# Will this change to a Trainium2 kernel pass its check?

The kernel runs 3 model parts in a row (pythia1b, helium, granmoe) on the 8 cores of one Trainium2 chip. It is written with Tile and Bass and kept as a source tree under src/, which a build step joins into one file. The check builds it, runs it in the instruction-level simulator with the race detector on, and compares the outputs with a reference. The source before the change passes.

## The change

~~~diff
--- a/src/granmoe/plan.py
+++ b/src/granmoe/plan.py
@@ -12,7 +12,7 @@
         self.angle_row = a("tail", 4992, "g_angle_row", [1, 64], BF, (0, 6))
         self.w_o = a("mlp", 36864, "g_w_o", [P, 1024], BF, (8, 10))
         self.keys = [a("hm", 3072 * j, f"g_keys{j}", [P, 24, 64], BF, (8, 9)) for j in range(3)]
-        self.v = [a("early", 32768 + 3072 * j, f"g_v{j}", [P, 24, 64], BF, (9, 10)) for j in range(3)]
+        self.v = [a("early", 20608 + 3072 * j, f"g_v{j}", [P, 24, 64], BF, (9, 10)) for j in range(3)]
         self.kt = a("early", 0, "g_kt", [P, PAIRS, KEYS], BF, (9, 10))
         self.y1 = a("small", 0, "g_y1", [P, K, ROWS], BF, (0, 11))
         self.sq = a("early", 14720, "g_sq", [P, K, ROWS], BF, (10, 10))
--- a/src/pythia1b/plan.py
+++ b/src/pythia1b/plan.py
@@ -48,7 +48,7 @@
         self.y = [a("late", 6144 + 3072 * j, f"y{j}", [P, 8, HALF], BF, (0, 10)) for j in range(2)]
         self.own = [[a("small", 6144 + 768 * (1 - h) + 384 * j, f"own{h}{j}", [P, HALF], BF, (5, 11)) for j in range(2)] for h in range(2)]
         self.seen = a("const", 1824, "seen", [1, 16], BF, (0, 1))
-        self.acc = [a("early", 24576, "acc0", [P, 4, HALF], F32, (10, 10)), a("early", 56320, "acc1", [P, 4, HALF], F32, (6, 6))]
+        self.acc = [a("early", 29824, "acc0", [P, 4, HALF], F32, (10, 10)), a("early", 56320, "acc1", [P, 4, HALF], F32, (6, 6))]
         self.rows = [[a("mlp", 16384 + 4096 * j, f"rows0{j}", [Q, 2, 8, P], BF, (10, 11)) for j in range(2)], a("small", 8448, "rows1", [Q, 2, 1, 256], BF, (6, 11))]
         self.late_rows = k.nc.dram_tensor("late_rows", [Q, 2, 8, 256], BF)
 
--- a/src/schedule.py
+++ b/src/schedule.py
@@ -51,7 +51,7 @@
 def attention_and_late_rows(k):
     p = k.py
     with Section(k) as s:
-        k.stream.run(s, helium_load.gate_up(k, 0))
+        k.stream.run(s, helium_load.gate_up(k, 0) + granmoe_load.projections(k) + helium_load.gate_up(k, 1))
         rest = scores.emit(k, s)
         up.tiles(k, s, LATE, (0,))
         project.turn_values(k, s)
@@ -84,7 +84,6 @@
         up.tiles(k, s, EARLY, (1, 2))
         fold.tile_on_dve(k, s, LATE, 1)
         up.tiles(k, s, EARLY, (3, 4))
-        k.stream.run(s, granmoe_load.projections(k))
     for j in range(2):
         k.x.gather_tiles(p.y[j][:], p.own[LATE][j][:])
 def helium(k):
@@ -92,8 +91,6 @@
     with Section(k) as s:
         last = [(f, *up.product(k, s, EARLY, f)) for f in (5, 6, 7)]
         up.finish(k, s, EARLY, *last[0])
-        wait(k.nc.sync, k.mark["hid", EARLY, 5])
-        k.stream.run(s, helium_load.gate_up(k, 1))
         gains = helium_norm.gains(k, s, 0)
         for one in last[1:]:
             up.finish(k, s, EARLY, *one)
@@ -106,15 +103,13 @@
         for f, made in enumerate(first):
             gate.finish(k, s, f, *made, root)
         gate.tiles(k, s, (3,), root)
+        k.stream.run(s, helium_load.down(k) + granmoe_load.output(k) + granmoe_load.cache(k, "k"))
     rows.send(k, p.late_rows, p.rows[LATE])
     with Section(k) as s:
         gate.tiles(k, s, (4, 5, 6), root)
         keys.pad(k, s)
-        k.stream.run(s, helium_load.down(k))
-        k.stream.run(s, granmoe_load.output(k))
-        k.stream.run(s, granmoe_load.cache(k, "k"))
+        k.stream.run(s, granmoe_load.cache(k, "v"))
     with Section(k) as s:
-        k.stream.run(s, granmoe_load.cache(k, "v"))
         helium_down.tiles(k, s, range(8))
     k.x.scatter_parts(k.he.recv[0][:], k.he.part[0][:])
     with Section(k) as s:
~~~

## Review

The diff moves acc0 in "early" to 29824, granmoe v to 20608, and several stream loads to earlier sections of src/schedule.py. This read opens src/schedule.py around those hunks: in what order do sections, stream runs and their waits stand before the change?

~~~text
$ cat -n src/schedule.py | sed -n '1,80p'
1	from src.common import rows, setup, warm
2	from src.common.exchange import Exchange
3	from src.common.kernel import Kernel
4	from src.common.names import ACT, ENG
5	from src.common.order import Section, wait
6	from src.granmoe import keys, load as granmoe_load, mix as granmoe_mix, norm as granmoe_norm, output, project as granmoe_project
7	from src.granmoe import rotation, scores as granmoe_scores
8	from src.granmoe.plan import Plan as GranmoePlan
9	from src.helium import down as helium_down, fold as helium_fold, gate, load as helium_load, norm as helium_norm
10	from src.helium.config import LAST
11	from src.helium.plan import Plan as HeliumPlan
12	from src.pythia1b import down, fold, load, mix, norm, project, scores, tables, up
13	from src.pythia1b.config import EARLY, LATE
14	from src.pythia1b.plan import Plan as PythiaPlan
15	EVEN, ODD = range(0, 16, 2), range(1, 16, 2)
16	def run(tc, ins, outs):
17	    k = Kernel(tc, ins, outs)
18	    setup.place(k)
19	    k.py, k.he, k.gr = PythiaPlan(k), HeliumPlan(k), GranmoePlan(k)
20	    targets = [*k.py.recv[LATE], *k.py.recv[EARLY], *k.py.y, k.gr.y1, *k.he.recv, k.gr.recv, k.he.rows, *k.py.rows[EARLY]]
21	    with tc.manual_schedule():
22	        setup.early(k)
23	        first_loads(k)
24	        k.x = Exchange(k, [t[:] for t in targets] + [k.py.late_rows[:, :, :, :]], 17)
25	        first_rows(k)
26	        attention_and_late_rows(k)
27	        late_exchange(k)
28	        helium(k)
29	        granmoe(k)
30	        ends(k)
31	        k.x.close()
32	    k.arena.close()
33	def first_loads(k):
34	    with Section(k) as s:
35	        load.rows(k, s)
36	        k.nc.scalar.preload_act_table(ACT.Sqrt)
37	        k.stream.batch(s, k.small[5], load.angles(k) + granmoe_load.angles(k), k.nc.scalar)
38	        k.stream.batch(s, k.small[0], k.vectors[0].loads(), k.nc.sync)
39	        k.stream.batch(s, k.small[1], k.vectors[1].loads(), k.nc.sync)
40	        wait(k.nc.gpsimd, k.mark["x", 2])
41	        s.frees(k.pool.up(k.nc.gpsimd.memset(k.py.seen[:], 0.0)), k.py.seen)
42	def first_rows(k):
43	    load.own_columns(k)
44	    with Section(k) as s:
45	        for name, marks in zip(("w_k", "w_q", "w_v"), (k.stream.run(s, w) for w in load.projections(k))):
46	            for i, mark in enumerate(marks):
47	                k.mark[name, i] = mark
48	        k.stream.run(s, load.weights(k))
49	        vectors, more = norm.emit(k, s)
50	        project.emit(k, s, vectors, more)
51	def attention_and_late_rows(k):
52	    p = k.py
53	    with Section(k) as s:
54	        k.stream.run(s, helium_load.gate_up(k, 0))
55	        rest = scores.emit(k, s)
56	        up.tiles(k, s, LATE, (0,))
57	        project.turn_values(k, s)
58	        for one in rest:
59	            scores.divide(k, s, *one)
60	        up.tiles(k, s, LATE, (1, 2))
61	        mix.turn(k, s, LATE)
62	        up.tiles(k, s, LATE, (3,))
63	        mix.values(k, s, LATE)
64	        up.tiles(k, s, LATE, (4,))
65	        mix.turn(k, s, EARLY)
66	        up.tiles(k, s, LATE, (5,))
67	        mix.values(k, s, EARLY)
68	        up.tiles(k, s, LATE, (6, 7))
69	        s.frees(k.mark["scores"], p.q, p.k)
70	    with Section(k) as s:
71	        tables.residual(k, s)
72	        rotation.spread(k, s)
73	    rotation.emit(k)
74	    for j, which in enumerate((EVEN, ODD)):
75	        with Section(k) as s:
76	            down.tiles(k, s, LATE, which)
77	        k.x.scatter_parts(p.recv[LATE][j][:], p.part[LATE][j][:])
78	def late_exchange(k):
79	    p = k.py
80	    with Section(k) as s:
~~~

The lines show gate_up(k, 0) at line 54 in the first attention section, and the change joins granmoe projections and gate_up(k, 1) there. This read continues src/schedule.py: which sections, waits and sends stand between the old and the new places of the loads?

~~~text
$ cat -n src/schedule.py | sed -n '78,157p'
78	def late_exchange(k):
79	    p = k.py
80	    with Section(k) as s:
81	        up.tiles(k, s, EARLY, (0,))
82	        wait(k.nc.vector, k.mark["hid", EARLY, 0])
83	        fold.tile_on_dve(k, s, LATE, 0)
84	        up.tiles(k, s, EARLY, (1, 2))
85	        fold.tile_on_dve(k, s, LATE, 1)
86	        up.tiles(k, s, EARLY, (3, 4))
87	        k.stream.run(s, granmoe_load.projections(k))
88	    for j in range(2):
89	        k.x.gather_tiles(p.y[j][:], p.own[LATE][j][:])
90	def helium(k):
91	    p = k.py
92	    with Section(k) as s:
93	        last = [(f, *up.product(k, s, EARLY, f)) for f in (5, 6, 7)]
94	        up.finish(k, s, EARLY, *last[0])
95	        wait(k.nc.sync, k.mark["hid", EARLY, 5])
96	        k.stream.run(s, helium_load.gate_up(k, 1))
97	        gains = helium_norm.gains(k, s, 0)
98	        for one in last[1:]:
99	            up.finish(k, s, EARLY, *one)
100	        k.nc.scalar.preload_act_table(ACT.Sqrt)
101	        gains += helium_norm.gains(k, s, 1)
102	        total = helium_norm.squares(k, s)
103	        first = [gate.first_products(k, s, gains), *(gate.products(k, s, f) for f in (1, 2))]
104	        rows.turn(k, s, p.own[LATE], (0, 1), p.rows[LATE], p.rows[LATE][:, :, 0])
105	        root = helium_norm.root(k, s, total)
106	        for f, made in enumerate(first):
107	            gate.finish(k, s, f, *made, root)
108	        gate.tiles(k, s, (3,), root)
109	    rows.send(k, p.late_rows, p.rows[LATE])
110	    with Section(k) as s:
111	        gate.tiles(k, s, (4, 5, 6), root)
112	        keys.pad(k, s)
113	        k.stream.run(s, helium_load.down(k))
114	        k.stream.run(s, granmoe_load.output(k))
115	        k.stream.run(s, granmoe_load.cache(k, "k"))
116	    with Section(k) as s:
117	        k.stream.run(s, granmoe_load.cache(k, "v"))
118	        helium_down.tiles(k, s, range(8))
119	    k.x.scatter_parts(k.he.recv[0][:], k.he.part[0][:])
120	    with Section(k) as s:
121	        helium_down.tiles(k, s, range(8, 16))
122	        output.zeros(k, s)
123	def granmoe(k):
124	    p, he = k.py, k.he
125	    with Section(k) as s:
126	        down.tiles(k, s, EARLY, EVEN[:2])
127	        helium_fold.tile(k, s, 0)
128	    k.x.send(k.gr.y1[:], he.own[0][:, LAST], repeat="R p t -> S p R t")
129	    k.x.scatter_parts(he.recv[1][:], he.part[1][:])
130	    with Section(k) as s:
131	        k.nc.scalar.preload_act_table(ACT.Sqrt)
132	        down.tiles(k, s, EARLY, EVEN[2:6])
133	        h, squared = granmoe_norm.rows(k, s)
134	        root = granmoe_norm.root(k, s, squared)
135	        there = granmoe_project.emit(k, s, h, root)
136	        down.tiles(k, s, EARLY, EVEN[6:])
137	    k.x.scatter_parts(p.recv[EARLY][0][:], p.part[EARLY][0][:])
138	    with Section(k) as s:
139	        new, _ = granmoe_project.turn(k, s, there)
140	        down.tiles(k, s, EARLY, ODD[:2])
141	        folded = helium_fold.tile_on_dve(k, s, 1)
142	        down.tiles(k, s, EARLY, ODD[2:4])
143	        rows.turn(k, s, he.own, (0, 1), he.rows, he.rows[:, :, :, 0], folded)
144	        helium_fold.arrived(k, s)
145	    rows.send_tiles(k, he.rows)
146	    with Section(k) as s:
147	        down.tiles(k, s, EARLY, ODD[4:])
148	        folded = fold.tile_on_dve(k, s, EARLY, 0)
149	    k.x.scatter_parts(p.recv[EARLY][1][:], p.part[EARLY][1][:])
150	    with Section(k) as s:
151	        turned = keys.pairs(k, s, range(12))
152	        wait(k.nc.sync, turned[5])
153	        rows.turn(k, s, p.own[EARLY], (0,), p.rows[EARLY][0], p.rows[EARLY][0][:, :, 0], folded)
154	        there = granmoe_scores.emit(k, s, turned)
155	        there = granmoe_mix.turn(k, s, there)
156	    rows.send(k, p.rows[EARLY][0], p.rows[EARLY][0])
157	    out = k.outs[0]
~~~

The lines show that the old gate_up(k, 1) had a sync wait on the "hid" EARLY 5 mark (line 95), which the change drops, and projections followed up.tiles EARLY 3 and 4. From the diff's src/pythia1b/plan.py: which tiles lie where in the arenas, with which spans?

~~~text
$ cat -n src/pythia1b/plan.py | sed -n '1,60p'
1	from src.common.names import BF, F32, P
2	from src.pythia1b.config import FF_TILES, HALF, K, Q, ROWS
3	class Plan:
4	    def __init__(self, k):
5	        a = k.arena.place
6	        self.w_k = a("early", 0, "w_k", [P, K, 256], BF, (0, 2))
7	        self.w_q = a("early", 8192, "w_q", [P, K, 256], BF, (0, 2))
8	        self.w_v = a("early", 16384, "w_v", [P, K, 256], BF, (0, 2))
9	        self.x = [a("early", 24576 + 4096 * i, f"x{i}", [P, 2048], BF, (0, 1)) for i in range(3)]
10	        self.xt = a("early", 36864, "xt", [P, K, ROWS], BF, (1, 2))
11	        self.ha = a("early", 49152, "ha", [P, K, ROWS + 2], BF, (1, 2))
12	        self.hm = a("hm", 0, "hm", [P, K, ROWS + 2], BF, (1, 6))
13	        self.w_o = a("mlp", 0, "w_o", [P, 2, 2048], BF, (0, 10))
14	        self.w_up = [a("mlp", 8192 * (1 + i), f"w_up{i}", [P, 4, 1024], BF, (0, 6)) for i in range(4)]
15	        self.w_down = [a("mlp", 8192 * (5 + i), f"w_down{i}", [P, 2, 2048], BF, (0, 10)) for i in range(4)]
16	        self.stats = a("att", 14208, "stats", [P, 2, 4, 6], F32, (1, 2))
17	        self.sums = a("att", 14400, "sums", [P, 2], F32, (1, 2))
18	        self.junk = a("att", 5376, "junk", [P, 2048], BF, (1, 1))
19	        self.mv = a("att", 14496, "mv", [P, 2, 3], F32, (1, 2))
20	        self.var = a("att", 14528, "var", [P, 2, 2], F32, (1, 2))
21	        self.split = a("att", 14560, "split", [P, 2, 2, 3], BF, (1, 2))
22	        self.mean = a("part", 6144, "mean_bc", [P, ROWS], F32, (2, 8))
23	        self.root = a("part", 7680, "root_bc", [P, ROWS], F32, (2, 8))
24	        self.tmp = [a("part", 9216 + 1536 * i, f"tmp{i}", [P, ROWS], F32, (2, 2)) for i in range(2)]
25	        self.pre = [a("part", 9216 + 768 * i, f"pre{i}", [P, HALF], F32, (3, 8)) for i in range(4)]
26	        self.folded = a("const", 1632, "folded", [P, 14, 2], F32, (2, 6))
27	        self.up_bias = a("const", 1760, "up_bias", [P, FF_TILES, 2], F32, (2, 6))
28	        self.soft = a("const", 1536, "soft", [Q, 4, 4], F32, (3, 4))
29	        self.bias = a("const", 1600, "bias_od", [P, 2], F32, (0, 11))
30	        self.xc = a("att", 2304, "xc", [P, 3, 256], BF, (1, 6))
31	        self.angle_rows = a("att", 1536, "angle_rows", [Q, 2, P], BF, (0, 1))
32	        self.angles = a("part", 2048, "angles", [Q, 4, 4, 32], BF, (0, 2))
33	        self.xct = a("att", 0, "xct", [P, 2, ROWS], BF, (0, 11))
34	        self.cos = a("att", 3840, "cos", [64, ROWS], BF, (0, 2))
35	        self.sin = a("att", 4608, "sin", [64, ROWS], BF, (0, 2))
36	        self.k = a("att", 5376, "k", [P, 2, ROWS], BF, (2, 4))
37	        self.q = a("att", 6912, "q", [P, 2, ROWS], BF, (2, 4))
38	        self.v = a("att", 8448, "v", [P, 3, 256], BF, (2, 4))
39	        self.vt = a("part", 0, "vt", [P, 2, ROWS], BF, (2, 4))
40	        self.turn = a("att", 9984, "turn", [64, 2, ROWS], F32, (2, 2))
41	        self.p = [a("att", 9984 + 768 * i, f"p{i}", [Q, ROWS], BF, (3, 4)) for i in range(4)]
42	        self.pt = [a("att", 3840, "pt_early", [P, 2, HALF], BF, (4, 4)), a("att", 13056, "pt_late", [P, 3, HALF], BF, (4, 4))]
43	        self.mix = [a("att", 1536, "mix_early", [P, 2, HALF], BF, (4, 10)), a("att", 4608, "mix_late", [P, 2, HALF], BF, (4, 5))]
44	        self.hid = [[a("hid", 3072 * (1 - h) + 384 * f, f"hid{h}{f}", [P, HALF], BF, (4, 5) if h else (6, 10)) for f in range(FF_TILES)] for h in range(2)]
45	        self.part = [[a("part", 3072 * j, f"part{h}{j}", [P, 8, HALF], BF, (5, 6) if h else (10, 11)) for j in range(2)] for h in range(2)]
46	        self.recv = [None, [a("late", 3072 * j, f"recv1{j}", [P, 8, HALF], BF, (0, 6)) for j in range(2)]]
47	        self.recv[0] = [a(*at, f"recv0{j}", [P, 8, HALF], BF, life) for j, (at, life) in enumerate(((("att", 2304), (7, 11)), (("mlp", 24576), (10, 11))))]
48	        self.y = [a("late", 6144 + 3072 * j, f"y{j}", [P, 8, HALF], BF, (0, 10)) for j in range(2)]
49	        self.own = [[a("small", 6144 + 768 * (1 - h) + 384 * j, f"own{h}{j}", [P, HALF], BF, (5, 11)) for j in range(2)] for h in range(2)]
50	        self.seen = a("const", 1824, "seen", [1, 16], BF, (0, 1))
51	        self.acc = [a("early", 24576, "acc0", [P, 4, HALF], F32, (10, 10)), a("early", 56320, "acc1", [P, 4, HALF], F32, (6, 6))]
52	        self.rows = [[a("mlp", 16384 + 4096 * j, f"rows0{j}", [Q, 2, 8, P], BF, (10, 11)) for j in range(2)], a("small", 8448, "rows1", [Q, 2, 1, 256], BF, (6, 11))]
53	        self.late_rows = k.nc.dram_tensor("late_rows", [Q, 2, 8, 256], BF)
~~~

Line 95's removed wait is on a hid mark, and hid lies in the region "hid"; which bytes gate_up(k, 1) overwrites is for the other plans to show. From the diff's a("early", ...) form in the plans: where does every arena placement in the helium plan lie, and who takes "early" and "mlp" bytes in src/helium?

~~~text
$ grep -rnE '\ba\("|arena|def run|def batch|k\.w_free|mark\[' src/helium
src/helium/gate.py:40:    k.mark["g", f % 2] = there
src/helium/plan.py:5:        a = k.arena.place
src/helium/plan.py:6:        self.w_gate = [a("early", at, f"w_gate{i}", [P, K, PARTS[i][1]], BF, (3, 8)) for i, at in enumerate((0, 32768))]
src/helium/plan.py:7:        self.w_up = [a("early", at, f"h_w_up{i}", [P, K, PARTS[i][1]], BF, (3, 8)) for i, at in enumerate((16384, 44544))]
src/helium/plan.py:8:        self.w_down = [a("mlp", 8192 * (1 + i), f"h_w_down{i}", [P, 2, 2048], BF, (8, 9)) for i in range(3)]
src/helium/plan.py:9:        self.w_down.append(a("mlp", 32768, "h_w_down3", [P, 1, 2048], BF, (8, 9)))
src/helium/plan.py:10:        self.g = [a("early", 56320 + 768 * i, f"g{i}", [P, ROWS], F32, (8, 8)) for i in range(2)]
src/helium/plan.py:11:        self.u = [a("early", 57856 + 768 * i, f"u{i}", [P, ROWS], F32, (8, 8)) for i in range(2)]
src/helium/plan.py:12:        self.root = a("early", 59392, "root", [P, ROWS], F32, (8, 8))
src/helium/plan.py:13:        self.sq = [a("att", 11520 + 1536 * i, f"sq{i}", [P, 4, ROWS], BF, (8, 8)) for i in range(2)]
src/helium/plan.py:14:        self.acc = [a("part", 0 + 1536 * i, f"h_acc{i}", [P, 2, ROWS], F32, (8, 8)) for i in range(2)]
src/helium/plan.py:15:        self.sums = a("small", 11008, "h_sums", [P, ROWS], BF, (8, 8))
src/helium/plan.py:16:        self.seen = a("small", 9472, "h_seen", [1, 16], BF, (10, 10))
src/helium/plan.py:17:        self.h = [a("att", 5376 + 3072 * j, f"h{j}", [P, 8, ROWS], BF, (8, 8)) for j in range(2)]
src/helium/plan.py:18:        self.hid = [a("hid", 384 * f, f"h_hid{f}", [P, ROWS], BF, (8, 9)) for f in range(len(FF))]
src/helium/plan.py:19:        self.part = [a("part", 6144 + 3072 * j, f"h_part{j}", [P, 8, ROWS], BF, (9, 10)) for j in range(2)]
src/helium/plan.py:20:        self.recv = [a("late", 3072 * j, f"h_recv{j}", [P, 8, ROWS], BF, (9, 11)) for j in range(2)]
src/helium/plan.py:21:        self.own = [a("small", 7680 + 384 * j, f"h_own{j}", [P, ROWS], BF, (10, 11)) for j in range(2)]
src/helium/plan.py:22:        self.rows = a("mlp", 8192, "h_rows", [96, 2, 2, 8, P], BF, (10, 11))
~~~

Tile w_up1 of helium starts at "early" 44544 and granmoe output shares "mlp" with pythia's w_up. The granmoe plan from the diff is still partly unseen. Where do its tiles lie?

~~~text
$ grep -rnE '\ba\("|PARTS|def place|class (Section|Stream|Arena)|^(K|ROWS|HALF|FF|PAIRS|KEYS|P|FF_TILES).* = ' src/granmoe
src/granmoe/config.py:1:ROWS, K = 24, 8
src/granmoe/config.py:2:PAIRS = 12
src/granmoe/config.py:3:KEYS = 321
src/granmoe/plan.py:6:        self.w_q = a("tail", 0, "g_w_q", [P, K, P], BF, (0, 10))
src/granmoe/plan.py:7:        self.w_kv = a("tail", 2048, "g_w_kv", [P, K, P], BF, (0, 10))
src/granmoe/plan.py:8:        self.rot = a("tail", 4096, "g_rot", [P, 3, P], BF, (0, 10))
src/granmoe/plan.py:9:        self.sel = a("small", 384, "g_sel", [P, 2, P], BF, (0, 6))
src/granmoe/plan.py:10:        self.swp = a("small", 896, "g_swp", [P, 2, P], BF, (0, 6))
src/granmoe/plan.py:11:        self.angles = a("tail", 4864, "g_angles", [P, 64], BF, (5, 6))
src/granmoe/plan.py:12:        self.angle_row = a("tail", 4992, "g_angle_row", [1, 64], BF, (0, 6))
src/granmoe/plan.py:13:        self.w_o = a("mlp", 36864, "g_w_o", [P, 1024], BF, (8, 10))
src/granmoe/plan.py:14:        self.keys = [a("hm", 3072 * j, f"g_keys{j}", [P, 24, 64], BF, (8, 9)) for j in range(3)]
src/granmoe/plan.py:15:        self.v = [a("early", 32768 + 3072 * j, f"g_v{j}", [P, 24, 64], BF, (9, 10)) for j in range(3)]
src/granmoe/plan.py:16:        self.kt = a("early", 0, "g_kt", [P, PAIRS, KEYS], BF, (9, 10))
src/granmoe/plan.py:17:        self.y1 = a("small", 0, "g_y1", [P, K, ROWS], BF, (0, 11))
src/granmoe/plan.py:18:        self.sq = a("early", 14720, "g_sq", [P, K, ROWS], BF, (10, 10))
src/granmoe/plan.py:19:        self.h = a("early", 15104, "g_h", [P, K, ROWS], BF, (10, 10))
src/granmoe/plan.py:20:        self.root = a("early", 15488, "g_root", [P, ROWS], F32, (10, 10))
src/granmoe/plan.py:21:        self.qkv = a("early", 15584, "g_qkv", [P, 2, ROWS], BF, (10, 10))
src/granmoe/plan.py:22:        self.qb = a("early", 15680, "g_qb", [P, PAIRS * 52], BF, (10, 10))
src/granmoe/plan.py:23:        self.vn = a("early", 16928, "g_vn", [ROWS, 64], BF, (10, 10))
src/granmoe/plan.py:24:        self.p = a("early", 17056, "g_p", [48, KEYS], BF, (10, 10))
src/granmoe/plan.py:25:        self.pt = a("early", 17728, "g_pt", [P, 3, 48], BF, (10, 10))
src/granmoe/plan.py:26:        self.mix = a("early", 18016, "g_mix", [P, ROWS], BF, (10, 10))
src/granmoe/plan.py:27:        self.y2 = a("early", 18112, "g_y2", [P, K, ROWS], BF, (11, 11))
src/granmoe/plan.py:28:        self.rows = a("early", 18496, "g_rows", [ROWS, 1024], BF, (11, 11))
src/granmoe/plan.py:29:        self.soft = a("early", 20544, "g_soft", [48, 4], F32, (10, 10))
src/granmoe/plan.py:30:        self.recv = a("small", 3072, "g_recv", [P, 8, 192], BF, (0, 11))
~~~

The placements need the lifetimes' meaning and the waiting rule of a stream run. From the diff's k.stream.run and Section, and the plans' k.arena.place: what do the shared files define, with which waits and frees?

~~~text
$ grep -rnE 'def |^class |wait|PARTS|free' src/common
src/common/evacuate.py:2:from src.common.order import wait
src/common/evacuate.py:3:def copy(k, engine, bank, ready, out, in_):
src/common/evacuate.py:4:    wait(engine, ready)
src/common/evacuate.py:6:        bank.free = k.act.up(engine.copy(out=out, in_=in_))
src/common/evacuate.py:8:        bank.free = k.dve.up(engine.tensor_copy(out=out, in_=in_))
src/common/evacuate.py:9:    return bank.free
src/common/evacuate.py:10:def add_column(k, engine, bank, ready, out, in_, column):
src/common/evacuate.py:11:    wait(engine, ready)
src/common/evacuate.py:13:        bank.free = k.act.up(engine.activation(out=out, in_=in_, func=ACT.Identity, bias=column, scale=1.0))
src/common/evacuate.py:15:        bank.free = k.dve.up(engine.tensor_scalar_add(out, in_, column))
src/common/evacuate.py:16:    return bank.free
src/common/evacuate.py:17:def add_tensor(k, bank, ready, out, in_, other, column=None):
src/common/evacuate.py:19:    wait(nc.vector, ready)
src/common/evacuate.py:24:    bank.free = k.dve.up(inst)
src/common/evacuate.py:25:    return bank.free
src/common/evacuate.py:26:def add_then_scale(k, bank, ready, out, in_, column, factor):
src/common/evacuate.py:27:    wait(k.nc.vector, ready)
src/common/evacuate.py:28:    bank.free = k.dve.up(k.nc.vector.tensor_scalar(out=out, in0=in_, scalar1=column, scalar2=factor, op0=ALU.add, op1=ALU.mult))
src/common/evacuate.py:29:    return bank.free
src/common/transpose.py:1:from src.common.order import wait
src/common/transpose.py:2:def into(k, bank, pairs, rows, *marks):
src/common/transpose.py:4:    wait(nc.tensor, bank.free, *marks)
src/common/warm.py:2:from src.common.order import wait
src/common/warm.py:3:def fill(k, s, n):
src/common/warm.py:6:    wait(k.nc.tensor, bank.free)
src/common/warm.py:9:    bank.free = k.pe.up(inst)
src/common/arena.py:15:class Arena:
src/common/arena.py:16:    def __init__(self, nc):
src/common/arena.py:26:    def close(self):
src/common/arena.py:28:    def place(self, region, at, name, shape, dtype, phases):
src/common/banks.py:2:class Bank:
src/common/banks.py:3:    def __init__(self, nc, i):
src/common/banks.py:7:        self.free = None
src/common/banks.py:8:class Banks:
src/common/banks.py:9:    def __init__(self, nc):
src/common/banks.py:12:    def next(self, section):
src/common/stream.py:1:from src.common.order import Count, wait
src/common/stream.py:3:class Stream:
src/common/stream.py:4:    def __init__(self, k):
src/common/stream.py:9:    def load(self, s, tensor, dst, src, queue=None):
(115 lines in all)
~~~

The grep was cut at 40 lines but pointed to src/common/stream.py with Stream at line 3 and load at line 9. Hazard: h_w_down (mlp 8192 onward) and g_keys (hm) overlap pythia's w_up and hm, read in the helium section. What does a stream load wait for?

~~~text
$ cat -n src/common/stream.py | sed -n '1,60p'
1	from src.common.order import Count, wait
2	LANES = 8
3	class Stream:
4	    def __init__(self, k):
5	        self.nc = k.nc
6	        self.lanes = [Count(k.tc, f"lane{i}") for i in range(LANES)]
7	        self.last = [None] * LANES
8	        self.turn = 0
9	    def load(self, s, tensor, dst, src, queue=None):
10	        i = self.turn % LANES
11	        self.turn += 1
12	        queue = queue or self.nc.sync
13	        wait(queue, self.last[i])
14	        self.last[i] = self.lanes[i].up(queue.dma_start(out=dst, in_=src), by=16)
15	        s.frees(self.last[i], tensor)
16	        return self.last[i]
17	    def batch(self, s, count, loads, queue):
18	        for _, dst, src in loads:
19	            mark = count.up(queue.dma_start(out=dst, in_=src), by=16)
20	        s.frees(mark, *(tensor for tensor, _, _ in loads))
21	        return mark
22	    def run(self, s, loads):
23	        return [self.load(s, tensor, dst, src) for tensor, dst, src in loads]
~~~

The stream module takes Count and wait from src/common/order.py at its line 1. Open is how a section boundary orders a load with older readers. What do Section, its tiles and its frees do on entry and exit?

~~~text
$ cat -n src/common/order.py | sed -n '1,80p'
1	class Count:
2	    def __init__(self, tc, name):
3	        self.name, self.sem = name, tc.alloc_semaphore(name)
4	        self.n = 0
5	        self.entry = 0
6	        self.seen = {}
7	    def up(self, inst, after=None, by=1):
8	        if after is not None and after[1] > after[0].entry:
9	            inst.wait_op(after[0].sem, after[1] - after[0].entry, "sem-ge")
10	        inst.then_inc(self.sem, by)
11	        self.n += by
12	        return self, self.n
13	def flat(marks):
14	    for mark in marks:
15	        if isinstance(mark, list):
16	            yield from flat(mark)
17	        elif mark is not None:
18	            yield mark
19	def wait(engine, *marks):
20	    for mark in flat(marks):
21	        count, value = mark
22	        if value > count.entry and value > count.seen.get(engine, 0):
23	            engine.wait_ge(count.sem, value - count.entry)
24	            count.seen[engine] = value
25	class Section:
26	    def __init__(self, k):
27	        self.k, self.done, self.last, self.constants = k, {}, {}, {}
28	    def __enter__(self):
29	        for count in self.k.counts:
30	            count.entry = count.n
31	            count.seen = {}
32	        self.guard = self.k.tc.tile_critical(done=self.done)
33	        self.guard.__enter__()
34	        self.banks = {}
35	        self.k.section = self
36	        return self
37	    def frees(self, mark, *tensors):
38	        count, value = mark
39	        assert value > count.entry, "a mark from before this section"
40	        for t in tensors:
41	            before = self.last.get((t.name, count.name))
42	            self.last[t.name, count.name] = (count, max(value, before[1] if before else 0), t)
43	    def __exit__(self, *exc):
44	        if exc[0] is None:
45	            for bank in self.banks.values():
46	                for mark in flat([bank.free]):
47	                    if mark[1] > mark[0].entry:
48	                        self.frees(mark, bank.tensor)
49	            for count, value, t in self.last.values():
50	                self.done.setdefault((count.sem, value - count.entry), []).append(t[:])
51	            for count in self.k.counts:
52	                if count.n > count.entry:
53	                    self.done.setdefault((count.sem, count.n - count.entry), [])
54	            if self.done:
55	                self.done[next(iter(self.done))].extend(t[:] for t in self.constants.values())
56	            self.k.section = None
57	        return self.guard.__exit__(*exc)
~~~

The grep of src/common pointed to src/common/arena.py with close at line 26 and place at line 28; lifetimes such as (3, 8) on w_gate and (10, 10) on acc0 are given in the plans. Is a phase pair checked, and do overlapping tiles get ordered by the arena?

~~~text
$ cat -n src/common/arena.py | sed -n '1,60p'
1	from concourse import mybir
2	from src.common.names import BF, F32
3	REGIONS = {
4	    "const": 2752,
5	    "late": 12288,
6	    "small": 12064,
7	    "mlp": 73728,
8	    "early": 61504,
9	    "hm": 12352,
10	    "att": 14592,
11	    "hid": 6144,
12	    "part": 12288,
13	    "tail": 5120,
14	}
15	class Arena:
16	    def __init__(self, nc):
17	        self.nc = nc
18	        self.base, at = (nc.sbuf_base + 31) // 32 * 32, 0
19	        self.guard = nc.sbuf_tensor("arena", [128, sum(REGIONS.values())], mybir.dt.uint8)
20	        self.guard.__enter__()
21	        self.start = {}
22	        for name, size in REGIONS.items():
23	            self.start[name] = at
24	            at += size
25	        self.placed = []
26	    def close(self):
27	        self.guard.__exit__(None, None, None)
28	    def place(self, region, at, name, shape, dtype, phases):
29	        size = {BF: 2, F32: 4}[dtype]
30	        for n in shape[1:]:
31	            size *= n
32	        assert at % 32 == 0 and at + size <= REGIONS[region], (name, at, size, REGIONS[region])
33	        lo = self.start[region] + at
34	        for other, a, b, life in self.placed:
35	            if lo < b and a < lo + size:
36	                assert phases[0] > life[1] or life[0] > phases[1], f"{name} {phases} meets {other} {life}"
37	        self.placed.append((name, lo, lo + size, phases))
38	        return self.nc.alloc_sbuf_tensor_at(name, shape, dtype, offset=self.base + lo)
~~~

For tiles that share bytes arena.place compares phase pairs and adds no wait, and Stream.load itself calls wait for its lane's last mark, as stream.py lines 9-16 show. Inside the section of lines 92-108, h_w_down, g_w_o and g_keys loads now share bytes with pythia's w_up and hm. Which lines of src/ use or wait on sync?

~~~text
$ grep -rnE 'nc\.sync|SyncE|queue' src
src/schedule.py:38:        k.stream.batch(s, k.small[0], k.vectors[0].loads(), k.nc.sync)
src/schedule.py:39:        k.stream.batch(s, k.small[1], k.vectors[1].loads(), k.nc.sync)
src/schedule.py:95:        wait(k.nc.sync, k.mark["hid", EARLY, 5])
src/schedule.py:152:        wait(k.nc.sync, turned[5])
src/schedule.py:158:    rows.store(k, [ENG.SP], [(k.nc.sync, p.rows[LATE][:, :, 0], out[192:384, 0:256]),
src/schedule.py:159:                            (k.nc.sync, p.late_rows[:, :, 1:8].rearrange("p t r f -> p t (r f)"), out[192:384, 256:])])
src/schedule.py:174:    rows.store(k, [ENG.SP], [(k.nc.sync, k.he.rows[:].rearrange("p t j r f -> p t (j r f)"), k.outs[1][:, :]),
src/schedule.py:175:                            *rows.halves([k.nc.sync] * 2, p.rows[EARLY], k.outs[0][0:192, :])])
src/common/stream.py:9:    def load(self, s, tensor, dst, src, queue=None):
src/common/stream.py:12:        queue = queue or self.nc.sync
src/common/stream.py:13:        wait(queue, self.last[i])
src/common/stream.py:14:        self.last[i] = self.lanes[i].up(queue.dma_start(out=dst, in_=src), by=16)
src/common/stream.py:17:    def batch(self, s, count, loads, queue):
src/common/stream.py:19:            mark = count.up(queue.dma_start(out=dst, in_=src), by=16)
src/common/rows.py:19:        for queue, rows, out in stores:
src/common/rows.py:22:            queue.dma_start(out=out, in_=rows)
src/common/rows.py:23:def halves(queues, tensors, out):
src/common/rows.py:25:    return [(queues[t], rows[:, t], tiles[t, :, :, j]) for j, rows in enumerate(tensors) for t in range(2)]
src/granmoe/project.py:28:    wait(nc.sync, vbank.free)
~~~

up.product for tiles 5, 6 and 7 at src/schedule.py line 93 stands in the section that now ends with down, output and cache k loads. From that line: which tiles does up.product read, on which engine, and what mark is left?

~~~text
$ cat -n src/pythia1b/up.py | sed -n '1,50p'
1	from src.common import matmul
2	from src.common.names import ACT, ALU, P
3	from src.common.order import wait
4	from src.pythia1b import norm
5	from src.pythia1b.config import HALF, K, LATE, columns
6	def product(k, s, half, f):
7	    p = k.py
8	    bank = k.banks.next(s)
9	    first = columns(half).start
10	    n = HALF + 2 if half == LATE else HALF
11	    pairs = [(p.w_up[c // 4][:, c % 4, f * P:(f + 1) * P], p.hm[:, c, first:first + n]) for c in range(K)]
12	    done = matmul.group(k, bank, bank.f[:, 0:n], pairs)
13	    s.frees(done, p.hm, *p.w_up)
14	    return bank, done
15	def finish(k, s, half, f, bank, done):
16	    nc, p = k.nc, k.py
17	    pre, kept, m = p.pre[f % 4], p.folded[:, 6 + f, :], None
18	    if half == LATE:
19	        wait(nc.vector, done)
20	        m = k.dve.up(nc.vector.tensor_tensor(out=kept, in0=bank.f[:, HALF:HALF + 2], in1=p.up_bias[:, f, :], op=ALU.add))
21	        s.frees(m, p.up_bias)
22	    m = norm.centre(k, bank, done, HALF, columns(half), pre, kept[:, 0:1], m, k.mark.get(("pre", f % 4)))
23	    wait(nc.scalar, m)
24	    there = k.act.up(nc.scalar.activation(out=p.hid[half][f][:], in_=pre[:], func=ACT.Gelu_apprx_tanh, bias=kept[:, 1:2], scale=1.0))
25	    k.mark["hid", half, f] = k.mark["pre", f % 4] = there
26	    s.frees(there, p.hid[half][f], pre, p.folded)
27	    s.frees(m, p.mean, p.root, p.folded)
28	def tiles(k, s, half, which):
29	    for f in which:
30	        finish(k, s, half, f, *product(k, s, half, f))
~~~

Those lines show product reading each p.w_up part and hm and returning the mark done, and the grep shows line 95 as the sync wait in that section, beside lane waits. From the moved stream.run calls: which tiles do down, output, cache and projections write, and which other lines use these tiles or ENG.SP?

~~~text
$ grep -rnE 'def (down|output|cache|gate_up|projections|loads|pad)\(|w_down|w_o\b|\.keys\b|w_kv|gr\.v\b|ENG\.SP|PARTS =|w_gate|he\.w_up' src
src/main.py:6:        "pythia1b_w_q": cols, "pythia1b_w_k": cols, "pythia1b_w_v": cols, "pythia1b_w_o": rows,
src/main.py:9:        "pythia1b_w_up": cols, "pythia1b_b_up": (SPLIT,), "pythia1b_w_down": rows,
src/main.py:10:        "helium_w_gate": cols, "helium_w_up": cols, "helium_w_down": rows,
src/main.py:11:        "granmoe_w_q": cols, "granmoe_w_k": cols, "granmoe_w_v": cols, "granmoe_w_o": rows,
src/schedule.py:158:    rows.store(k, [ENG.SP], [(k.nc.sync, p.rows[LATE][:, :, 0], out[192:384, 0:256]),
src/schedule.py:174:    rows.store(k, [ENG.SP], [(k.nc.sync, k.he.rows[:].rearrange("p t j r f -> p t (j r f)"), k.outs[1][:, :]),
src/common/vectors.py:19:    def loads(self):
src/pythia1b/down.py:8:    pairs = [(p.w_o[:, m, cols], p.mix[half][:, m, :]) for m in range(HEAD_TILES)]
src/pythia1b/down.py:9:    pairs += [(p.w_down[f // 2][:, f % 2, cols], p.hid[half][f][:]) for f in range(FF_TILES)]
src/pythia1b/down.py:19:    s.frees(done, p.w_o, *p.w_down, p.mix[half], *p.hid[half])
src/pythia1b/plan.py:13:        self.w_o = a("mlp", 0, "w_o", [P, 2, 2048], BF, (0, 10))
src/pythia1b/plan.py:15:        self.w_down = [a("mlp", 8192 * (5 + i), f"w_down{i}", [P, 2, 2048], BF, (0, 10)) for i in range(4)]
src/pythia1b/load.py:21:def projections(k):
src/pythia1b/load.py:30:    loads += [(p.w_o, p.w_o[:], tiles(w("w_o")[:, :]))]
src/pythia1b/load.py:31:    return loads + [(t, t[:], tiles(w("w_down")[256 * i:256 * i + 256, :])) for i, t in enumerate(p.w_down)]
src/granmoe/output.py:12:        done = matmul.group(k, bank, bank.f[:, ROWS * d:ROWS * (d + 1)], [(p.w_o[:, P * d:P * (d + 1)], p.mix[:])], there)
src/granmoe/output.py:14:    s.frees(done, p.mix, p.w_o)
src/granmoe/project.py:8:    for i, w in enumerate((p.w_q, p.w_kv)):
src/granmoe/project.py:13:    s.frees(done, p.h, p.w_q, p.w_kv)
src/granmoe/plan.py:7:        self.w_kv = a("tail", 2048, "g_w_kv", [P, K, P], BF, (0, 10))
src/granmoe/plan.py:13:        self.w_o = a("mlp", 36864, "g_w_o", [P, 1024], BF, (8, 10))
src/granmoe/plan.py:14:        self.keys = [a("hm", 3072 * j, f"g_keys{j}", [P, 24, 64], BF, (8, 9)) for j in range(3)]
src/granmoe/load.py:8:def projections(k):
src/granmoe/load.py:11:            (p.w_kv, p.w_kv[:, :, 0:64], tiles(k.ins["granmoe_w_k"][:, :])),
src/granmoe/load.py:12:            (p.w_kv, p.w_kv[:, :, 64:128], tiles(k.ins["granmoe_w_v"][:, :]))]
src/granmoe/load.py:13:def cache(k, which):
src/granmoe/load.py:14:    tensors = k.gr.keys if which == "k" else k.gr.v
src/granmoe/load.py:17:def output(k):
src/granmoe/load.py:18:    return [(k.gr.w_o, k.gr.w_o[:], k.ins["granmoe_w_o"][:, :])]
src/granmoe/keys.py:10:        src = p.keys[j][:, 2 * i:2 * i + 2, :].rearrange("p b e -> p (b e)")
src/granmoe/keys.py:14:    s.frees(done, *p.keys)
src/granmoe/keys.py:17:def pad(k, s):
src/granmoe/keys.py:18:    t = k.gr.keys[2]
src/helium/down.py:8:    pairs = [(p.w_down[f // 2][0:n, f % 2, d * P:(d + 1) * P], p.hid[f][0:n]) for f, n in enumerate(FF)]
src/helium/down.py:19:    s.frees(done, *p.w_down, *p.hid)
src/helium/config.py:3:PARTS = [(0, 512), (512, 368)]
src/helium/gate.py:14:    for w, out in zip((p.w_gate, p.w_up), outs):
src/helium/gate.py:18:    s.frees(done, p.w_gate[f // 4], p.w_up[f // 4], *p.h)
src/helium/gate.py:27:        for w, out in zip((p.w_gate, p.w_up), outs):
src/helium/plan.py:6:        self.w_gate = [a("early", at, f"w_gate{i}", [P, K, PARTS[i][1]], BF, (3, 8)) for i, at in enumerate((0, 32768))]
(48 lines in all)
~~~

The last lines show cache writing g_keys, output writing g_w_o, and gate indexing weights by f // 4; the loader of h_w_down was cut off. keys.pad's write and Tile's treatment inside a critical section stay unread. Does the race detector meet the unordered loads beside up.product?

## Verdict

1. The change moves loads to earlier sections, shifts g_v and acc0, and drops the sync wait of src/schedule.py line 95.
2. Placement: g_v takes "early" 20608 to 29824 (3 times 3072) and acc0 begins at 29824. Phases (9,10) and (10,10) follow w_gate and h_w_up (3,8), so arena.py lines 34-36 accept them. Gate tiles 4 to 6 use part 1 by f // 4 (gate.py line 18), so the g_v load in their section misses their weights.
3. gate_up(k, 1) earlier covers "early" 32768 to 56320; x2, xt and ha there end by phase 2. Likely safe.
4. Heaviest risk: the section of lines 92-108 runs up.product for EARLY 5, 6, 7. up.py line 11 reads every w_up part ("mlp" 8192 to 40960) and hm. Formerly output and cache k loads stood in the next section. Now g_w_o at "mlp" 36864 and g_keys at "hm" 0 are written in the same section; h_w_down likely too, its loader being unread.
5. stream.py line 13 makes sync wait for its lane alone. The grep for nc.sync shows no other wait in that section once line 95 goes. Nothing read orders these writes after the matmuls.
6. Open: g_keys2 against keys.pad, now in the following section, and Tile's own treatment inside tile_critical. Neither likely supplies the missing order. A data race is the likely result.

Forecast: data race.

## The check

~~~text
tile_stack_pythia1b_helium_granmoe.py: 49 modules, 1496 lines
E   concourse.bass_interp.WorkerRaceCondition: Worker process crashed during simulation: 1 (exit code 1), 2 (exit code 1), 3 (exit code 1), 4 (exit code 1), 5 (exit code 1), 6 (exit code 1), 7 (exit code 1), 8 (exit code 1)
E   Worker 1 raised bass_rust.RaceCondition: Single-core race (core 0)
E   WRITE(timed_kernel/h_w_down0_198) without proper synchronization with prior op READ(timed_kernel/w_up0_113) which is PE instruction #623, but this WRITE is only synchronized with PE instructions through #622. The current op is SDMA packets on HWDGE queue of SP (qSPDynamicHW) engines 0,1,2,3,4,5,6,7,8,9,10,11,12,13,14,15 (#44 on engine 0).
E   Prior Instruction I-1566 :  PE Matmult wait:S[act]>=47 out=[dt.float32@bank1_set:[[512, 128], [1, 192]]] in=[dt.bfloat16@timed_kernel/hm_111_set:[[6176, 128], [1, 192]], dt.bfloat16@timed_kernel/w_up0_113_set+640:[[4096, 128], [1, 128]]] start_tensor_calc=True stop_tensor_calc=False tile_size=(128, 128) tile_position=(0, 0)  layer=timed_kernel
E   Current Instruction I-1854 :  SP DMACopy wait:S[pe]>=64 out=[dt.bfloat16@timed_kernel/h_w_down0_198_set:[[4096, 128], [2048, 2], [1, 2048]]] in=[dt.bfloat16@helium_w_down_set:[[2048, 128], [262144, 2], [1, 2048]]] queue=qSPDynamicHW mode=Copy oob_is_err=True cce_op=AluOpType.bypass single_packet=False ant_dge_precooked=True  update:S[lane0]+=16 layer=timed_kernel
E   Prior READ AP: PhysicalAccessPattern(ap=[[4096, 128], [1, 128]], offset=640, dtype=dt.bfloat16, dynamic_ap_info=None, memref='timed_kernel/w_up0_113', memsetref='timed_kernel/w_up0_113_set', shape_register=None, bass_ap=None)
E   Current WRITE AP: PhysicalAccessPattern(ap=[[4096, 128], [2048, 2], [1, 2048]], offset=0, dtype=dt.bfloat16, dynamic_ap_info=None, memref='timed_kernel/h_w_down0_198', memsetref='timed_kernel/h_w_down0_198_set', shape_register=None, bass_ap=None)
E   Shadow view of prior READ:721
E   Shadow view of current WRITE:1031
E   Prior Instruction Traceback:
E     File "test_sim_stack_pythia1b_helium_granmoe.py", line 1161, in test_tile_stack_pythia1b_helium_granmoe
E       _rtest()
E     File "test_sim_stack_pythia1b_helium_granmoe.py", line 867, in test_tile_stack_pythia1b_helium_granmoe
E       _ret = tile_stack_pythia1b_helium_granmoe_kernel(tc, ins, outs)
E     File "src/main.py:15, in tile_stack_pythia1b_helium_granmoe_kernel
E       schedule__run(tc, ins, outs)
E     File "src/schedule.py:28, in schedule__run
E       schedule__helium(k)
E     File "src/schedule.py:92, in schedule__helium
E       last = [(f, *pythia1b_up__product(k, s, pythia1b_config__EARLY, f)) for f in (5, 6, 7)]
E     File "src/pythia1b/up.py:12, in pythia1b_up__product
E       done = common_matmul__group(k, bank, bank.f[:, 0:n], pairs)
E     File "src/common/matmul.py:7, in common_matmul__group
E       inst = nc.tensor.matmul(out, lhsT=left, rhs=right, start=i == 0, stop=i == last)
E   Current Instruction Traceback:
E     File "test_sim_stack_pythia1b_helium_granmoe.py", line 1161, in test_tile_stack_pythia1b_helium_granmoe
E       _rtest()
E     File "test_sim_stack_pythia1b_helium_granmoe.py", line 867, in test_tile_stack_pythia1b_helium_granmoe
E       _ret = tile_stack_pythia1b_helium_granmoe_kernel(tc, ins, outs)
E     File "src/main.py:15, in tile_stack_pythia1b_helium_granmoe_kernel
E       schedule__run(tc, ins, outs)
E     File "src/schedule.py:28, in schedule__run
E       schedule__helium(k)
E     File "src/schedule.py:106, in schedule__helium
E       k.stream.run(s, helium_load__down(k) + granmoe_load__output(k) + granmoe_load__cache(k, "k"))
E     File "src/common/stream.py:23, in run
E       return [self.load(s, tensor, dst, src) for tensor, dst, src in loads]
E     File "src/common/stream.py:14, in load
E       self.last[i] = self.lanes[i].up(queue.dma_start(out=dst, in_=src), by=16)
E   caused by RuntimeError: in instruction I-1854: OpDebugInfo(OpDebugInfoData { op_name: None, tensorizer_id: None, filename: Some("tile_stack_pythia1b_helium_granmoe.py"), lineno: Some(181), bass_funcname: Some("common_stream__Stream.load"), kernel_name: Some("test_tile_stack_pythia1b_helium_granmoe:timed_kernel"), 
E   (The other workers' errors are in this exception's `raised`, and on stderr.)
1 failed
~~~

## Finding the cause

The race detector answered the question: the h_w_down0 write from src/schedule.py line 106 is unordered with the w_up0 read of up.product. The grep showed keys.pad taking k.gr.keys[2], which the moved cache load writes too. What does keys.pad write, and with what waits?

~~~text
$ cat -n src/granmoe/keys.py | sed -n '1,40p'
1	from src.common import evacuate
2	from src.common.names import P
3	from src.common.order import wait
4	from src.granmoe.config import TILES
5	def pair(k, s, i):
6	    nc, p = k.nc, k.gr
7	    bank = k.banks.next(s)
8	    wait(nc.tensor, bank.free)
9	    for j, n in TILES:
10	        src = p.keys[j][:, 2 * i:2 * i + 2, :].rearrange("p b e -> p (b e)")
11	        inst = nc.tensor.matmul(bank.f[:, P * j:P * j + n], lhsT=src, rhs=k.use(k.ident)[:, 0:n], start=True, stop=True)
12	    done = k.pe.up(inst)
13	    there = evacuate.copy(k, nc.scalar if i % 2 else nc.vector, bank, done, p.kt[:, i, 0:320], bank.f[:, 0:320])
14	    s.frees(done, *p.keys)
15	    s.frees(there, p.kt)
16	    return there
17	def pad(k, s):
18	    t = k.gr.keys[2]
19	    s.frees(k.pool.up(k.nc.gpsimd.memset(t[64:128], 0.0)), t)
20	def pairs(k, s, which):
21	    return [pair(k, s, i) for i in which]
~~~

keys.pad's side is one half of the g_keys2 question left open; the other half is the cache loader, from src/granmoe/load.py line 13 on. Which part of each g_keys and g_v tile does it write, and what do projections write besides w_kv?

~~~text
$ cat -n src/granmoe/load.py | sed -n '1,25p'
1	from src.common.names import P
2	from src.granmoe.config import TILES
3	def tiles(ap):
4	    return ap.rearrange("(k p) n -> p k n", p=P)
5	def angles(k):
6	    t = k.gr.angle_row
7	    return [(t, t[:, 32 * i:32 * i + 32], k.ins[name][0:1, :]) for i, name in enumerate(("granmoe_cos", "granmoe_sin"))]
8	def projections(k):
9	    p = k.gr
10	    return [(p.w_q, p.w_q[:], tiles(k.ins["granmoe_w_q"][:, :])),
11	            (p.w_kv, p.w_kv[:, :, 0:64], tiles(k.ins["granmoe_w_k"][:, :])),
12	            (p.w_kv, p.w_kv[:, :, 64:128], tiles(k.ins["granmoe_w_v"][:, :]))]
13	def cache(k, which):
14	    tensors = k.gr.keys if which == "k" else k.gr.v
15	    src = k.ins[f"granmoe_{which}_past"]
16	    return [(tensors[j], tensors[j][0:n], src[:, 0, P * j:P * j + n, :].rearrange("b p e -> p b e")) for j, n in TILES]
17	def output(k):
18	    return [(k.gr.w_o, k.gr.w_o[:], k.ins["granmoe_w_o"][:, :])]
~~~

gate.py lines 14 to 27 showed weights taken by f // 4 for the freeing alone, and g_v is loaded beside gate tiles 4 to 6. Which weight part, engine and marks do the gate products use?

~~~text
$ cat -n src/helium/gate.py | sed -n '1,60p'
1	from src.common.names import ACT, ALU, P
2	from src.common.order import wait
3	from src.helium.config import FF, K, ROWS
4	ORDER = [2 * r + j for j in range(2) for r in range(8)]
5	def step(k, w, f, out, i):
6	    nc, p, n, c = k.nc, k.he, FF[f], ORDER[i]
7	    weights = w[f // 4][:, c, f % 4 * P:f % 4 * P + n]
8	    return nc.tensor.matmul(out, lhsT=weights, rhs=p.h[c % 2][:, c // 2, :], start=i == 0, stop=i == K - 1)
9	def products(k, s, f):
10	    nc, p, n = k.nc, k.he, FF[f]
11	    bank = k.banks.next(s)
12	    wait(nc.tensor, bank.free)
13	    outs = [bank.f[0:n, 0:ROWS], bank.f[0:n, ROWS:2 * ROWS]]
14	    for w, out in zip((p.w_gate, p.w_up), outs):
15	        for i in range(K):
16	            inst = step(k, w, f, out, i)
17	    done = k.pe.up(inst)
18	    s.frees(done, p.w_gate[f // 4], p.w_up[f // 4], *p.h)
19	    return (bank, bank), outs, done
20	def first_products(k, s, gains):
21	    nc, p = k.nc, k.he
22	    banks = [k.banks.next(s) for _ in range(2)]
23	    wait(nc.tensor, *(bank.free for bank in banks))
24	    outs = [bank.f[:, 0:ROWS] for bank in banks]
25	    for i in range(K):
26	        wait(nc.tensor, gains[i])
27	        for w, out in zip((p.w_gate, p.w_up), outs):
28	            inst = step(k, w, 0, out, i)
29	    return banks, outs, k.pe.up(inst)
30	def finish(k, s, f, banks, outs, done, root):
31	    nc, p, n = k.nc, k.he, FF[f]
32	    g, u = p.g[f % 2], p.u[f % 2]
33	    wait(nc.vector, done, root, k.mark.get(("g", f % 2)))
34	    banks[0].free = k.dve.up(nc.vector.tensor_tensor(out=g[0:n], in0=outs[0], in1=p.root[0:n], op=ALU.mult))
35	    wait(nc.scalar, banks[0].free)
36	    b = k.act.up(nc.scalar.activation(out=g[0:n], in_=g[0:n], func=ACT.Silu))
37	    banks[1].free = k.dve.up(nc.vector.tensor_tensor(out=u[0:n], in0=outs[1], in1=p.root[0:n], op=ALU.mult))
38	    wait(nc.vector, b, banks[1].free)
39	    there = k.dve.up(nc.vector.tensor_tensor(out=p.hid[f][0:n], in0=g[0:n], in1=u[0:n], op=ALU.mult))
40	    k.mark["g", f % 2] = there
41	    s.frees(there, p.hid[f], g, u, p.root)
42	    s.frees(b, g)
43	def tiles(k, s, which, root):
44	    for f in which:
45	        finish(k, s, f, *products(k, s, f), root)
~~~

The failing load's destination is h_w_down0, from helium_load.down in the grep's cut-off part. The moved list at src/schedule.py line 106 starts with it. Which tiles do down and gate_up write, and in what order do they come?

~~~text
$ cat -n src/helium/load.py | sed -n '1,40p'
1	from src.common.names import P
2	from src.helium.config import PARTS
3	def tiles(ap):
4	    return ap.rearrange("(k p) n -> p k n", p=P)
5	def gate_up(k, part):
6	    first, n = PARTS[part]
7	    loads = []
8	    for t, name in ((k.he.w_gate[part], "helium_w_gate"), (k.he.w_up[part], "helium_w_up")):
9	        src = tiles(k.ins[name][:, first:first + n])
10	        loads += [(t, t[:, c:c + 8, :], src[:, c:c + 8, :]) for c in (0, 8)]
11	    return loads
12	def down(k):
13	    p, w = k.he, k.ins["helium_w_down"]
14	    loads = [(p.w_down[i], p.w_down[i][:], tiles(w[256 * i:256 * i + 256, :])) for i in range(3)]
15	    return loads + [(p.w_down[3], p.w_down[3][0:112, 0, :], w[768:880, :])]
~~~

A mark handed back by matmul.group is what up.product returns as done. The traceback names src/common/matmul.py line 7 as the reading instruction. On which count and at which matmul of the group is that mark raised?

~~~text
$ cat -n src/common/matmul.py | sed -n '1,20p'
1	from src.common.order import wait
2	def group(k, bank, out, pairs, *marks):
3	    nc = k.nc
4	    wait(nc.tensor, bank.free, *marks)
5	    last = len(pairs) - 1
6	    for i, (left, right) in enumerate(pairs):
7	        inst = nc.tensor.matmul(out, lhsT=left, rhs=right, start=i == 0, stop=i == last)
8	    return k.pe.up(inst)
~~~

down writes h_w_down0 to 3, gate_up its two weights, pad rows 64 to 128 of g_keys2; gate steps read part f // 4, and matmul.group marks the last matmul on k.pe. Is one sync wait on the last up.product mark enough to order all the moved loads?

The message names the SP DMA write of h_w_down0 against the PE read of w_up0 (instruction 623). Both lie at "mlp" 8192 (src/helium/plan.py line 8, src/pythia1b/plan.py line 14). up.product reads w_up for EARLY tiles 5, 6 and 7 in the section opened in helium, and src/schedule.py line 106 of the changed file now loads h_w_down, g_w_o and g_keys in that same section. Stream.load itself waits on a lane mark, not on these matmuls, and the message shows the DMA synchronized with PE only through 622. The section boundary before the old lines 113-115 was the order that the move took away. g_w_o over w_up3 and g_keys over hm lack the same order. The mark of tile 7 comes after all these reads on PE.

~~~diff
--- a/src/schedule.py
+++ b/src/schedule.py
@@ -103,6 +103,7 @@
         for f, made in enumerate(first):
             gate.finish(k, s, f, *made, root)
         gate.tiles(k, s, (3,), root)
+        wait(k.nc.sync, last[-1][2])
         k.stream.run(s, helium_load.down(k) + granmoe_load.output(k) + granmoe_load.cache(k, "k"))
     rows.send(k, p.late_rows, p.rows[LATE])
     with Section(k) as s:
~~~

The check likely passes: sync holds the down, output and key loads until the tile 7 product is done, which orders them after the reads of w_up and hm. A later race at g_v or acc0 is less likely, as their neighbours end in earlier sections.

~~~text
tile_stack_pythia1b_helium_granmoe.py: 49 modules, 1497 lines
Relative error of output 0 in the simulator: 3.685e-03
Relative error of output 1 in the simulator: 4.546e-03
Relative error of output 2 in the simulator: 4.608e-03
1 passed
~~~

## Why

In src/schedule.py the change put the down, output and key-cache loads into the helium section where up.product multiplies EARLY tiles 5, 6 and 7. h_w_down0 and w_up0 both start at "mlp" 8192, and Stream.load itself passes wait no mark but the last one of its lane. The race detector reported the h_w_down0 write on SP's queue as synchronized with PE only through instruction 622, against the w_up0 read at 623. With a sync wait on tile 7's product mark added before these loads, the check passed. That wait stands before the g_w_o and g_keys loads too, so the runs do not isolate whether these would also have raced.

In these versions, the h_w_down0 load over w_up0 failed inside up.product's last section without a wait on its last mark, and held in a later section or behind that wait.

Read before the verdict: src/schedule.py:1-80, src/schedule.py:78-157, src/pythia1b/plan.py:1-60, src/common/stream.py:1-60, src/common/order.py:1-80, src/common/arena.py:1-60, src/pythia1b/up.py:1-50.
